# Will this change to a Trainium2 kernel pass its check?

The kernel runs 3 model parts in a row (ditl, santa, persimmon) on the 8 cores of one Trainium2 chip. It is written with Tile and Bass and kept as a source tree under src/, which a build step joins into one file. The check builds it, runs it in the instruction-level simulator with the race detector on, and compares the outputs with a reference. The source before the change passes.

## The change

~~~diff
--- a/src/common/warm.py
+++ b/src/common/warm.py
@@ -2,9 +2,9 @@
 def one(env, bank):
     c = env.consts
     return env.nc.tensor.matmul(env.arena.bank(bank), c.ones[:], c.blocks[:].rearrange("p b f -> p (b f)"), start=True, stop=True)
-def half(env, bank):
-    c = env.consts
-    return env.nc.tensor.matmul(env.arena.bank(bank)[:, 0:256], c.ones[:], c.blocks[:, 0:2].rearrange("p b f -> p (b f)"), start=True, stop=True)
+def part(env, out, start=True):
+    c, n = env.consts, out.shape[1]
+    return env.nc.tensor.matmul(out, c.ones[:], c.blocks[:, 0:2].rearrange("p b f -> p (b f)")[:, 0:n], start=start, stop=True, skip_group_check=True)
 def pace(env, bank):
     def f(count, n):
         env.nc.tensor.wait_ge(count.sem, count.n)
--- a/src/ditl/attention.py
+++ b/src/ditl/attention.py
@@ -75,11 +75,12 @@
 def run(env, m):
     nc, c = env.nc, env.consts
     def start(s):
-        qkv.last(env, m, s)
+        qkv.last(env, m, s, lambda: maxima(env, m, s, 0, 2, 1, 2))
         queries.append(s.act.n)
-        for i in (2, 3):
-            maxima(env, m, s, 0, i, 1, i)
+        maxima(env, m, s, 0, 3, 1, 3)
         p.read = [s.dve.n - 1, s.dve.n]
+        for _ in range(8):
+            warm.one(env, 6)
         return combine(env, m, s, 0)
     def scores(u):
         nc.tensor.wait_ge(s.act.sem, queries[0])
@@ -92,7 +93,7 @@
     queries, part = [], modulation()
     with section(env, "a_attention", 1) as s:
         p = Pipeline(env, s, cfg.SCALE)
-        p.run([unit(env, m, g, h) for g in range(2) for h in range(2)], start, scores, lambda: combine(env, m, s, 1), {(0, 2): lambda: next(part), (0, 4): lambda: next(part)}, lambda bank: warm.half(env, bank))
+        p.run([unit(env, m, g, h) for g in range(2) for h in range(2)], start, scores, lambda: combine(env, m, s, 1), {(0, 2): lambda: next(part), (0, 4): lambda: next(part)}, lambda *args: warm.part(env, *args))
         s.free(s.pe, m.q, m.k, m.v, m.pt, m.mw, m.mixq, c.ident, c.ones, c.blocks, *env.arena.banks(0))
         s.free(s.dve, m.q, m.mw, m.mx, m.rec, m.mixq, c.blocks, *env.arena.banks(0, 2, 6, 7))
         s.free(s.act, m.pt, *env.arena.banks(4, 5), at=max(p.freed))
--- a/src/ditl/pipeline.py
+++ b/src/ditl/pipeline.py
@@ -1,5 +1,5 @@
 from src.common.types import ACT, BF16
-TURNED = slice(448, 512)
+TURNED, FREE = slice(448, 512), slice(264, 440)
 SCORES = {(0, 0): 0, (0, 2): 1, (0, 4): 2, (0, 6): 3, (1, 0): 4, (1, 1): 5, (1, 3): 6, (1, 5): 7}
 class Unit:
     def __init__(self, turn, shift, keys, weigh, norm, after=None):
@@ -34,7 +34,7 @@
         for k, unit in enumerate(units):
             if k:
                 nc.tensor.wait_ge(s.act.sem, self.freed[self.tiles % 2])
-                idle(4 + self.tiles % 2)
+                idle(self.env.arena.bank(4 + self.tiles % 2)[:, 0:256])
             nc.tensor.wait_ge(s.dve.sem, self.ready)
             for j in range(8):
                 b = self.tiles % 2
@@ -47,7 +47,7 @@
                     nc.tensor.wait_ge(s.dve.sem, normed[(k + 1) % 2])
                     nc.tensor.wait_ge(s.act.sem, self.copied)
                     if k:
-                        idle(6 + (k + 1) % 2)
+                        idle(self.out(k + 1)[:, 0:256])
                     self.turn(units[k + 1], k + 1)
                 if (k, j) in SCORES:
                     step = SCORES[k, j]
@@ -61,15 +61,15 @@
                 before = (k, j, self.freed[b])
                 if (k, j) in steps:
                     steps[k, j]()
-                elif k > 1:
-                    idle(0)
+                elif j and (k, j) not in SCORES:
+                    idle(self.out(k)[:, FREE], False)
                 if j == 2 and self.late:
                     late, bank, count = self.late
                     late.after(s, bank, count)
                     self.late, self.copied = None, s.act.n
         self.weigh(units, *before)
         for _ in range(6):
-            idle(0)
+            idle(self.env.arena.bank(0)[:, 0:256])
         late, bank, count = self.late
         late.after(s, bank, count)
 
--- a/src/ditl/qkv.py
+++ b/src/ditl/qkv.py
@@ -42,9 +42,11 @@
 class Half:
     def __init__(self, env, m, s, g):
         self.env, self.m, self.s, self.g, self.nc, self.xs = env, m, s, g, env.nc, (m.xs0, m.xs1)[g]
-    def turned(self, i, b, engines):
+    def turned(self, i, b, engines, between=None):
         nc, m, s, ps = self.nc, self.m, self.s, self.env.arena.bank(b)
         for k in range(8):
+            if k == 4 and between:
+                between()
             last = nc.tensor.matmul(ps, m.wf[:, i, k, :], self.xs[:, :, k, :], start=k == 0, stop=k == 7)
         n = s.pe.up(last)
         for h, eng in enumerate(engines):
@@ -90,9 +92,9 @@
         half.values(6)
         next(steps)
         free(env, m, s, m.xs1, (5, 6))
-def last(env, m, s):
+def last(env, m, s, between):
     half = Half(env, m, s, 1)
-    half.turned(Q, 7, (env.nc.scalar, env.nc.scalar))
+    half.turned(Q, 7, (env.nc.scalar, env.nc.scalar), between)
     s.free(s.pe, m.wf, m.xs1)
     s.free(s.act, m.qkb)
 
~~~

## Review

The change moves one maxima call into the middle of a matmul accumulation group and writes idle matmuls into live banks. How does src/ditl/attention.py define maxima and combine?

~~~text
$ cat -n src/ditl/attention.py | sed -n '1,80p'
1	from src.ditl.pipeline import Pipeline, Unit
2	from src.common import warm
3	from src.common.section import section
4	from src.common.types import AX, BF16, MAX, MIN, MUL
5	from src.ditl import config as cfg
6	from src.ditl import mod, qkv
7	def unit(env, m, g, h):
8	    nc, c, index = env.nc, env.consts, 2 * g + h
9	    lo, free = 64 * h, 64 - 64 * h
10	    queries = m.q[:, h, g].rearrange("p r i -> p (r i)")
11	    keys = m.k[:, h].rearrange("p g r i -> p (g r i)")
12	    def key(j):
13	        def f(bank):
14	            last = nc.tensor.matmul(bank, keys[:, j * 128 : (j + 1) * 128], queries, start=True, stop=True)
15	            return last, bank, m.pt[:, index % 2, j, :]
16	        return f
17	    def turn(t):
18	        return nc.tensor.transpose(t, m.mw[:, index, :], c.ident[:])
19	    def shift(t):
20	        out = queries[free : free + 64].rearrange("p (b f) -> p b f", b=4)
21	        src = t[free : free + 64].unsqueeze(1).broadcast_to([64, 4, 128])
22	        return nc.vector.tensor_tensor(out=out, in0=src, in1=c.blocks[free : free + 64], op=MUL)
23	    def weigh(j, bank):
24	        for i in range(4):
25	            last = nc.tensor.matmul(bank[:, 65 * i : 65 * i + 65], m.pt[:, index % 2, j, i * 128 : (i + 1) * 128], m.v[:, j, h, :],
26	                                    start=j == 0 and i == 0, stop=j == 7, skip_group_check=True)
27	        return last
28	    def norm(s, bank):
29	        out = bank[:, 0:260].rearrange("p (t f) -> p t f", t=4)
30	        rec = m.rec[:, index, :]
31	        n = s.dve.up(nc.vector.reciprocal(rec, out[:, :, 64]))
32	        nc.vector.wait_ge(s.dve.sem, n)
33	        s.dve.up(nc.vector.tensor_tensor(out=m.mixq[:, 4 * g : 4 * g + 4, lo : lo + 64], in0=out[:, :, 0:64],
34	                                         in1=rec.unsqueeze(2).broadcast_to([128, 4, 64]), op=MUL))
35	    def after(s, bank, n):
36	        t, mix = bank.bitcast(BF16)[:, 0:512], (m.mix0, m.mix1)[g]
37	        nc.tensor.wait_ge(s.dve.sem, n)
38	        for i in range(4):
39	            last = nc.tensor.transpose(t[:, i * 128 : (i + 1) * 128], m.mixq[:, 4 * g + i, :], c.ident[:])
40	        nc.scalar.wait_ge(s.pe.sem, s.pe.up(last))
41	        s.act.up(nc.scalar.copy(mix[:], t))
42	        s.free(s.act, mix)
43	    return Unit(turn, shift, [key(j) for j in range(8)], weigh, norm, after if h else None)
44	def maxima(env, m, s, g, step, b, i):
45	    nc, pair = env.nc, env.arena.bank(2 * (step % 2), 2)
46	    flat = lambda t, rows, h, part: t[rows, h, part].rearrange("p r i -> p (r i)")
47	    for h in range(2):
48	        rows = slice(64 * h, 64 * h + 64)
49	        last = nc.tensor.matmul(pair[:, h, :], flat(m.q, rows, h, g)[:, i * 128 : (i + 1) * 128], flat(m.k, rows, h, b), start=True, stop=True)
50	    nc.vector.wait_ge(s.pe.sem, s.pe.up(last))
51	    return s.dve.up(nc.vector.tensor_reduce(out=m.mx[:, g, b, :, i], in_=pair, axis=AX, op=MAX, negate=True))
52	def combine(env, m, s, g):
53	    env.nc.vector.wait_ge(s.dve.sem, s.dve.n)
54	    for h in range(2):
55	        out = m.mw[:, 2 * g + h, 64 - 64 * h : 68 - 64 * h]
56	        n = s.dve.up(env.nc.vector.tensor_tensor(out=out, in0=m.mx[:, g, 0, h], in1=m.mx[:, g, 1, h], op=MIN))
57	    return n
58	def first(env, m, s, b, tiles, keys=0):
59	    nc = env.nc
60	    nc.tensor.wait_ge(s.act.sem, keys)
61	    for i in tiles:
62	        if s.read[i % 2]:
63	            nc.tensor.wait_ge(s.dve.sem, s.read[i % 2])
64	        s.read[i % 2] = maxima(env, m, s, 0, i, b, i)
65	    s.free(s.pe, m.q, m.k, *env.arena.banks(0, 2))
66	    s.free(s.dve, m.mx, *env.arena.banks(0, 2))
67	def early(env, m):
68	    with section(env, "a_early", 1) as s:
69	        s.read = [0, 0]
70	        first(env, m, s, 0, (0, 1))
71	def between(env, m, s, keys):
72	    s.read = [0, 0]
73	    yield first(env, m, s, 0, (2, 3))
74	    yield first(env, m, s, 1, (0, 1), keys())
75	def run(env, m):
76	    nc, c = env.nc, env.consts
77	    def start(s):
78	        qkv.last(env, m, s)
79	        queries.append(s.act.n)
80	        for i in (2, 3):
~~~

Which banks, semaphores and groups does src/ditl/pipeline.py use around each idle call that the change redirects?

~~~text
$ cat -n src/ditl/pipeline.py | sed -n '1,80p'
1	from src.common.types import ACT, BF16
2	TURNED = slice(448, 512)
3	SCORES = {(0, 0): 0, (0, 2): 1, (0, 4): 2, (0, 6): 3, (1, 0): 4, (1, 1): 5, (1, 3): 6, (1, 5): 7}
4	class Unit:
5	    def __init__(self, turn, shift, keys, weigh, norm, after=None):
6	        self.turn, self.shift, self.keys, self.weigh, self.norm, self.after = turn, shift, keys, weigh, norm, after
7	class Pipeline:
8	    def __init__(self, env, s, scale):
9	        self.env, self.nc, self.s, self.scale = env, env.nc, s, scale
10	        self.read, self.freed = [0, 0], [0, 0]
11	        self.tiles = self.copied = self.hold = 0
12	        self.late = None
13	    def out(self, k):
14	        return self.env.arena.bank(6 + k % 2)
15	    def turn(self, unit, k):
16	        nc, s, t = self.nc, self.s, self.out(k)[:, TURNED].bitcast(BF16)
17	        nc.tensor.wait_ge(s.dve.sem, max(self.maxed[k // 2], self.hold))
18	        nc.tensor.wait_ge(s.act.sem, self.copied)
19	        nc.vector.wait_ge(s.pe.sem, s.pe.up(unit.turn(t)))
20	        self.ready = s.dve.up(unit.shift(t))
21	    def weigh(self, units, k, j, n):
22	        nc, s, unit = self.nc, self.s, units[k]
23	        nc.tensor.wait_ge(s.act.sem, n)
24	        last = unit.weigh(j, self.out(k))
25	        if j == 7:
26	            nc.vector.wait_ge(s.pe.sem, s.pe.up(last))
27	            unit.norm(s, self.out(k))
28	            self.late = (unit, self.out(k), s.dve.n) if unit.after else None
29	    def run(self, units, start, scores, combine, steps, idle):
30	        nc, s = self.nc, self.s
31	        self.maxed = [start(s), None]
32	        self.turn(units[0], 0)
33	        before, normed = None, [0, 0]
34	        for k, unit in enumerate(units):
35	            if k:
36	                nc.tensor.wait_ge(s.act.sem, self.freed[self.tiles % 2])
37	                idle(4 + self.tiles % 2)
38	            nc.tensor.wait_ge(s.dve.sem, self.ready)
39	            for j in range(8):
40	                b = self.tiles % 2
41	                self.tiles += 1
42	                nc.tensor.wait_ge(s.act.sem, self.freed[b])
43	                last, src, dst = unit.keys[j](self.env.arena.bank(4 + b))
44	                nc.scalar.wait_ge(s.pe.sem, s.pe.up(last))
45	                self.freed[b] = s.act.up(nc.scalar.activation(dst, src, ACT.Exp, scale=self.scale))
46	                if j == 7 and k + 1 < len(units):
47	                    nc.tensor.wait_ge(s.dve.sem, normed[(k + 1) % 2])
48	                    nc.tensor.wait_ge(s.act.sem, self.copied)
49	                    if k:
50	                        idle(6 + (k + 1) % 2)
51	                    self.turn(units[k + 1], k + 1)
52	                if (k, j) in SCORES:
53	                    step = SCORES[k, j]
54	                    nc.tensor.wait_ge(s.dve.sem, self.read[step % 2])
55	                    self.read[step % 2] = scores(step)
56	                    if step == 7:
57	                        self.maxed[1] = combine()
58	                if before:
59	                    self.weigh(units, *before)
60	                    normed[before[0] % 2] = s.dve.n if before[1] == 7 else normed[before[0] % 2]
61	                before = (k, j, self.freed[b])
62	                if (k, j) in steps:
63	                    steps[k, j]()
64	                elif k > 1:
65	                    idle(0)
66	                if j == 2 and self.late:
67	                    late, bank, count = self.late
68	                    late.after(s, bank, count)
69	                    self.late, self.copied = None, s.act.n
70	        self.weigh(units, *before)
71	        for _ in range(6):
72	            idle(0)
73	        late, bank, count = self.late
74	        late.after(s, bank, count)
~~~

What do turned and values in src/ditl/qkv.py write and wait for, and in which banks?

~~~text
$ cat -n src/ditl/qkv.py | sed -n '1,80p'
1	from src.common.section import section
2	from src.common.types import ACT, ADD, MUL
3	from src.ditl import mod
4	Q, K, V = range(3)
5	def load(env, m):
6	    for i, n in enumerate("qkv"):
7	        env.nc.sync.dma_start(out=m.b3[:, i, :], in_=env.ins[f"ditl_b_{n}"][:].unsqueeze(0))
8	def prepare(env, m):
9	    nc = env.nc
10	    for h, lo in ((0, 64), (1, 0)):
11	        nc.vector.memset(m.k[lo : lo + 64, h], 1.0)
12	    nc.vector.memset(m.mw[:], 0.0)
13	def fold(env, m, which):
14	    nc, a, c, w = env.nc, env.arena, env.consts, env.stream.get("a_qkv")
15	    with section(env, "a_fold", which) as s:
16	        ps = a.bank(6)
17	        mod.first_columns(env, m, s, ps)
18	        ready = s.dve.n
19	        nc.scalar.wait_ge(s.dve.sem, ready)
20	        for k in range(8):
21	            scale = m.cols[:, k : k + 1]
22	            if k < 5:
23	                nc.vector.wait_ge(s.dve.sem, ready)
24	                s.dve.up(nc.vector.tensor_scalar(out=m.wf[:, :, k, :], in0=w[:, :, k, :], scalar1=scale, scalar2=None, op0=MUL))
25	            else:
26	                s.act.up(nc.scalar.activation(m.wf[:, :, k, :], w[:, :, k, :], ACT.Copy, scale=scale))
27	        nc.tensor.wait_ge(s.dve.sem, ready)
28	        for i in (Q, K):
29	            col = ps[:, 16 + i : 17 + i]
30	            for k in range(8):
31	                nc.tensor.matmul(col, w[:, i, k, :], m.sh[:, k : k + 1], start=k == 0, stop=False)
32	            nc.tensor.matmul(col, m.b3[0:1, i, :], c.ones[0:1, 0:1], start=False, stop=True)
33	        row = ps[0:1, 128:256]
34	        for k in range(8):
35	            nc.tensor.matmul(row, m.sh[:, k : k + 1], w[:, V, k, :], start=k == 0, stop=False)
36	        nc.vector.wait_ge(s.pe.sem, s.pe.up(nc.tensor.matmul(row, c.ones[0:1, 0:1], m.b3[0:1, V, :], start=False, stop=True)))
37	        s.dve.up(nc.vector.tensor_copy(m.qkb[:], ps[:, 16:18]))
38	        s.dve.up(nc.vector.tensor_copy(m.vrow[:], row))
39	        s.free(s.pe, w, m.z0, m.sh, m.b3, c.ones, *a.banks(6))
40	        s.free(s.dve, w, m.sh, m.cols, m.bm1, m.wf, m.qkb, m.vrow, *a.banks(6))
41	        s.free(s.act, w, m.cols, m.wf)
42	class Half:
43	    def __init__(self, env, m, s, g):
44	        self.env, self.m, self.s, self.g, self.nc, self.xs = env, m, s, g, env.nc, (m.xs0, m.xs1)[g]
45	    def turned(self, i, b, engines):
46	        nc, m, s, ps = self.nc, self.m, self.s, self.env.arena.bank(b)
47	        for k in range(8):
48	            last = nc.tensor.matmul(ps, m.wf[:, i, k, :], self.xs[:, :, k, :], start=k == 0, stop=k == 7)
49	        n = s.pe.up(last)
50	        for h, eng in enumerate(engines):
51	            rows = slice(64 * h, 64 * h + 64)
52	            out, src, bias = (m.q, m.k)[i][rows, h, self.g].rearrange("p r i -> p (r i)"), ps[rows], m.qkb[rows, i : i + 1]
53	            eng.wait_ge(s.pe.sem, n)
54	            if eng is nc.vector:
55	                s.dve.up(nc.vector.tensor_scalar_add(out, src, bias))
56	            else:
57	                s.act.up(nc.scalar.activation(out, src, ACT.Identity, bias=bias))
58	        for up in {nc.vector: s.dve, nc.scalar: s.act}[engines[0]], {nc.vector: s.dve, nc.scalar: s.act}[engines[1]]:
59	            s.free(up, (m.q, m.k)[i], *self.env.arena.banks(b))
60	    def values(self, b):
61	        nc, m, s, c, ps = self.nc, self.m, self.s, self.env.consts, self.env.arena.bank(b)
62	        nc.tensor.matmul(ps.rearrange("p (j f) -> p j f", j=4), c.ones[0:1, :], m.vrow[:].unsqueeze(1).broadcast_to([1, 4, 128]), start=True, stop=False, skip_group_check=True)
63	        for j in range(4):
64	            for k in range(8):
65	                for r in range(2):
66	                    last = nc.tensor.matmul(ps[64 * r : 64 * r + 64, 128 * j : 128 * j + 128], self.xs[:, 2 * j + r, k, :], m.wf[:, V, k, :], start=False, stop=k == 7, skip_group_check=True)
67	        nc.scalar.wait_ge(s.pe.sem, s.pe.up(last))
68	        s.act.up(nc.scalar.copy(m.v[:, 4 * self.g : 4 * self.g + 4, :, 0:64], ps.rearrange("p (j h f) -> p j h f", j=4, h=2)))
69	        s.free(s.act, m.v, *self.env.arena.banks(b))
70	def free(env, m, s, xs, banks):
71	    s.free(s.pe, m.wf, xs, m.vrow, env.consts.ones, *env.arena.banks(*banks))
72	    s.free(s.dve, m.qkb)
73	    s.free(s.act, m.qkb)
74	def first(env, m):
75	    nc = env.nc
76	    with section(env, "a_qkv0", 0) as s:
77	        half = Half(env, m, s, 0)
78	        half.turned(K, 0, (nc.vector, nc.scalar))
79	        half.turned(Q, 1, (nc.vector, nc.scalar))
80	        half.values(4)
~~~

attention.py lines 44-51 show maxima has no PE wait before its matmuls, and qkv.py lines 45-48 show turned accumulates k 0 to 7 in bank b. Hazards: maxima split into that group, bank reuse at the section start, start=False idles in live banks 6 and 7, counts in p.read. What do run and modulation free and write?

~~~text
$ cat -n src/ditl/attention.py | sed -n '75,140p'
75	def run(env, m):
76	    nc, c = env.nc, env.consts
77	    def start(s):
78	        qkv.last(env, m, s)
79	        queries.append(s.act.n)
80	        for i in (2, 3):
81	            maxima(env, m, s, 0, i, 1, i)
82	        p.read = [s.dve.n - 1, s.dve.n]
83	        return combine(env, m, s, 0)
84	    def scores(u):
85	        nc.tensor.wait_ge(s.act.sem, queries[0])
86	        return maxima(env, m, s, 1, u, u % 2, u // 2)
87	    def modulation():
88	        ps = env.arena.bank(7)
89	        yield from mod.partial(env, m, s, 1, ps[:, 264:296], ps[:, 296:424])
90	        p.hold = s.dve.n
91	        yield
92	    queries, part = [], modulation()
93	    with section(env, "a_attention", 1) as s:
94	        p = Pipeline(env, s, cfg.SCALE)
95	        p.run([unit(env, m, g, h) for g in range(2) for h in range(2)], start, scores, lambda: combine(env, m, s, 1), {(0, 2): lambda: next(part), (0, 4): lambda: next(part)}, lambda bank: warm.half(env, bank))
96	        s.free(s.pe, m.q, m.k, m.v, m.pt, m.mw, m.mixq, c.ident, c.ones, c.blocks, *env.arena.banks(0))
97	        s.free(s.dve, m.q, m.mw, m.mx, m.rec, m.mixq, c.blocks, *env.arena.banks(0, 2, 6, 7))
98	        s.free(s.act, m.pt, *env.arena.banks(4, 5), at=max(p.freed))
99	        s.free(s.act, *env.arena.banks(6, 7))
~~~

qkv.py lines 50-59 show the two engines of turned raise their own counters, so with scalar twice no DVE count is raised there. Which banks do the sections in src/ditl/qkv.py hold, and what does last free?

~~~text
$ cat -n src/ditl/qkv.py | sed -n '74,110p'
74	def first(env, m):
75	    nc = env.nc
76	    with section(env, "a_qkv0", 0) as s:
77	        half = Half(env, m, s, 0)
78	        half.turned(K, 0, (nc.vector, nc.scalar))
79	        half.turned(Q, 1, (nc.vector, nc.scalar))
80	        half.values(4)
81	        free(env, m, s, m.xs0, (0, 4))
82	def second(env, m, between):
83	    nc = env.nc
84	    with section(env, "a_qkv1", 0) as s:
85	        half = Half(env, m, s, 1)
86	        half.turned(K, 5, (nc.scalar, nc.scalar))
87	        keys = s.act.n
88	        steps = between(s, lambda: keys)
89	        next(steps)
90	        half.values(6)
91	        next(steps)
92	        free(env, m, s, m.xs1, (5, 6))
93	def last(env, m, s):
94	    half = Half(env, m, s, 1)
95	    half.turned(Q, 7, (env.nc.scalar, env.nc.scalar))
96	    s.free(s.pe, m.wf, m.xs1)
97	    s.free(s.act, m.qkb)
~~~

pipeline.py line 14 puts the outputs in banks 6 and 7 and line 2 puts the turned columns at 448 to 512, beside the new FREE columns 264 to 440. How does section order one section after another, and what does free do?

~~~text
$ cat -n src/common/section.py | sed -n '1,80p'
1	from contextlib import contextmanager
2	ENGINES = ("pe", "act", "dve", "pool", "sp")
3	class Count:
4	    def __init__(self, sem):
5	        self.sem, self.n = sem, 0
6	    def up(self, inst, by=1):
7	        inst.then_inc(self.sem, by)
8	        self.n += by
9	        return self.n
10	class Section:
11	    def __init__(self, sems, done):
12	        self.done = done
13	        for name, sem in zip(ENGINES, sems):
14	            setattr(self, name, Count(sem))
15	    def free(self, count, *tensors, at=None):
16	        self.done.setdefault((count.sem, count.n if at is None else at), []).extend(t[:] for t in tensors)
17	@contextmanager
18	def section(env, name, which=0):
19	    done = {}
20	    s = Section(env.sems[which], done)
21	    with env.tc.tile_critical(name=name, done=done):
22	        yield s
23	        for e in ENGINES:
24	            c = getattr(s, e)
25	            if c.n:
26	                done.setdefault((c.sem, c.n), [])
~~~

attention.py line 89 shows the modulation step writing bank 7 columns 264 to 424 within FREE, and section.py lines 15-26 hand ordering to tile_critical. Where is partial defined, and which lines touch those columns?

~~~text
$ grep -rnE 'def |264|296|ps\b|\.hold' src/ditl/mod.py
5:def load(env, m):
7:def load_first(env, m):
9:def silu(env, m):
10:    nc, c, ps = env.nc, env.consts, env.arena.bank(1)[:, 0:1]
14:    nc.tensor.matmul(ps, m.srow[:], c.ones[0:1, 0:1], start=True, stop=True)
15:    nc.vector.tensor_copy(m.sc[:], ps)
16:def partial(env, m, s, part, ps, t):
20:        last = nc.tensor.matmul(ps[:, i : i + 1], w[:, i * 128 : (i + 1) * 128], m.sc[:], start=True, stop=True)
23:        own = nc.vector.scalar_tensor_tensor(out=m.own[:, 0:n], in0=m.bmod[:, 16 : 16 + n], scalar=1.0 / CORES, in1=ps[:, 0:n], op0=MUL, op1=ADD)
25:        own = nc.vector.tensor_copy(m.own[:, 0:n], ps[:, 0:n])
33:def first_columns(env, m, s, ps):
37:            last = nc.tensor.matmul(ps[:, 8 * h + k : 8 * h + k + 1], m.z0[:, 1024 * h + k : 1024 * h + 1024 : 8], c.ones[0:8, 0:1], start=True, stop=True)
39:    s.dve.up(nc.vector.tensor_tensor(out=m.sh[:], in0=ps[:, 0:8], in1=m.bm1[:, 0], op=ADD))
40:    s.dve.up(nc.vector.scalar_tensor_tensor(out=m.cols[:, 0:8], in0=ps[:, 8:16], scalar=1.0, in1=m.bm1[:, 1], op0=ADD, op1=ADD))
41:def columns(env, m, s):
42:    nc, c, n, first, ps = env.nc, env.consts, cfg.KT, TILES[0], env.arena.bank(7)
45:        last = nc.tensor.matmul(ps[:, i : i + 1], m.z1[:, at : at + 128], c.ones[0:8, 0:1], start=True, stop=True)
47:    s.dve.up(nc.vector.tensor_copy(m.cols[:, cfg.C_SHIFT2 : cfg.C_SHIFT2 + n], ps[:, 0:n]))
48:    s.dve.up(nc.vector.tensor_scalar_add(m.cols[:, cfg.C_SCALE2 : cfg.C_SCALE2 + n], ps[:, n : 2 * n], 1.0))
51:def gate(env, m, s, g, b, engine):
~~~

The idle matmuls on FREE write with start false into a bank that holds live sums. What do the documentation pages say of start, stop and zeroing in a PSUM bank?

~~~text
$ grep -rnE 'start=|has_written|zero region|skip_group|tile_critical|same bank' docs
(library or docs, not printed)
~~~

The grep pointed to 02-psum.md lines 105-150 on zeroing the bits. How are groups tracked?

~~~text
$ cat -n docs/trainium-docs/memories/02-psum.md | sed -n '100,179p'
(library or docs, not printed)
~~~

The grep pointed to 02-tile.md lines 118-140 for tile_critical. When do the engines of a section with done wait for earlier users, and at which instruction?

~~~text
$ cat -n docs/trainium-docs/programming-models/02-tile.md | sed -n '114,180p'
(library or docs, not printed)
~~~

The grep listed partial at src/ditl/mod.py line 16 with readers of ps on DVE at lines 23 and 25. Which count covers those readers, and is the bank 7 data read after hold?

~~~text
$ cat -n src/ditl/mod.py | sed -n '14,50p'
14	    nc.tensor.matmul(ps, m.srow[:], c.ones[0:1, 0:1], start=True, stop=True)
15	    nc.vector.tensor_copy(m.sc[:], ps)
16	def partial(env, m, s, part, ps, t):
17	    nc, c, n, w = env.nc, env.consts, TILES[part], env.stream.get(f"a_mod{part}")
18	    rows = (m.part0, m.part1)[part]
19	    for i in range(n):
20	        last = nc.tensor.matmul(ps[:, i : i + 1], w[:, i * 128 : (i + 1) * 128], m.sc[:], start=True, stop=True)
21	    nc.vector.wait_ge(s.pe.sem, s.pe.up(last))
22	    if part:
23	        own = nc.vector.scalar_tensor_tensor(out=m.own[:, 0:n], in0=m.bmod[:, 16 : 16 + n], scalar=1.0 / CORES, in1=ps[:, 0:n], op0=MUL, op1=ADD)
24	    else:
25	        own = nc.vector.tensor_copy(m.own[:, 0:n], ps[:, 0:n])
26	    nc.tensor.wait_ge(s.dve.sem, s.dve.up(own))
27	    k = s.pe.up(nc.tensor.transpose(t[0:n], m.own[:, 0:n], c.ident32[:]))
28	    s.free(s.pe, w, m.sc, m.own, c.ident32)
29	    yield
30	    nc.vector.wait_ge(s.pe.sem, k)
31	    s.dve.up(nc.vector.tensor_copy(rows[:], t[0:n]))
32	    s.free(s.dve, m.own, rows, *([m.bmod] if part else []))
33	def first_columns(env, m, s, ps):
34	    nc, c = env.nc, env.consts
35	    for h in range(2):
36	        for k in range(8):
37	            last = nc.tensor.matmul(ps[:, 8 * h + k : 8 * h + k + 1], m.z0[:, 1024 * h + k : 1024 * h + 1024 : 8], c.ones[0:8, 0:1], start=True, stop=True)
38	    nc.vector.wait_ge(s.pe.sem, s.pe.up(last))
39	    s.dve.up(nc.vector.tensor_tensor(out=m.sh[:], in0=ps[:, 0:8], in1=m.bm1[:, 0], op=ADD))
40	    s.dve.up(nc.vector.scalar_tensor_tensor(out=m.cols[:, 0:8], in0=ps[:, 8:16], scalar=1.0, in1=m.bm1[:, 1], op0=ADD, op1=ADD))
41	def columns(env, m, s):
42	    nc, c, n, first, ps = env.nc, env.consts, cfg.KT, TILES[0], env.arena.bank(7)
43	    for i in range(2 * n):
44	        at = (cfg.C_SHIFT2 - first + i) * 128
45	        last = nc.tensor.matmul(ps[:, i : i + 1], m.z1[:, at : at + 128], c.ones[0:8, 0:1], start=True, stop=True)
46	    nc.vector.wait_ge(s.pe.sem, s.pe.up(last))
47	    s.dve.up(nc.vector.tensor_copy(m.cols[:, cfg.C_SHIFT2 : cfg.C_SHIFT2 + n], ps[:, 0:n]))
48	    s.dve.up(nc.vector.tensor_scalar_add(m.cols[:, cfg.C_SCALE2 : cfg.C_SCALE2 + n], ps[:, n : 2 * n], 1.0))
49	    s.free(s.pe, m.z1, c.ones)
50	    s.free(s.dve, m.cols, *env.arena.banks(7))
~~~

mod.py lines 20-31 and attention.py line 90 put the DVE reads of bank 7 under hold. The memory page says that a start=True matmul clears the bits of the whole bank in the 32-partition quadrants it writes, that, once the bits of its elements are known, a start=False matmul adds to the elements whose bit is set and replaces the others, and that in the simulator a matmul with skip_group_check=True opens no group. The Tile page says that in a section with done=, Tile orders each instruction of the body behind earlier work on the tensors that the instruction accesses; the kernel has to list true values. Does the changed kernel pass the check?

## Verdict

1. The change puts maxima step 2 inside the Q group, adds eight matmuls in bank 6 and moves idles to live banks.
2. Q accumulates in bank 7, step 2 writes banks 0 and 1 (attention.py 45-49), so bits and group checks stay separate. It reads m.q part 0 while ACT later writes part 1 (qkv.py 52).
3. Both engines of last are scalar, so DVE counts are still 1 and 2 for p.read. The PE count of Q becomes 2, and qkv.py 49-53 and the free of wf and xs1 take it from s.pe.n.
4. The idle columns 264 to 440 miss weigh (0 to 260, attention.py 25) and the turned columns (448 to 512). start=False clears no bits. weigh j=0 starts the bank before the unit's first idle on FREE, which comes at j=1 or later (pipeline.py 58-65), and the next turn goes to the other bank.
5. Modulation uses bank 7 columns 264 to 424 during k=0, when idles use bank 6. The turn at (0, 7) waits for hold (pipeline.py 17) before idles reach bank 7. late.after at j=2 of k=2 is also in the other bank, and (2, 7) waits for copied.
6. The eight matmuls in bank 6 precede turn on PE; Tile adds their wait for the values read.
7. Final idles in bank 0 follow the maxed wait of turn at (1, 7). The weightiest risk, clearing partial sums, does not fire.

Forecast: passes.

## The check

~~~text
tile_stack_ditl_santa_persimmon.py: 50 modules, 2253 lines
Relative error of output 0 in the simulator: 2.437e-03
Relative error of output 1 in the simulator: 4.868e-03
Relative error of output 2 in the simulator: 5.099e-03
1 passed
~~~

## What the pass rests on

The changed kernel passed, with relative errors from 2.437e-03 to 5.099e-03. The safety of the idles in the live output bank rests most on start being False in the idle call on FREE, since a start=True matmul clears the bits of the whole bank in the quadrants it writes. Do the outputs come out wrong when that argument alone is taken away?

The False passed to the idle on FREE in src/ditl/pipeline.py keeps the written bits of columns 0 to 259, where weigh sums the eight key tiles. With start=True each such idle clears the bits of the bank, so the next weigh overwrites the sums instead of adding. Both the numerators and the sums in column 64 lose the earlier tiles, so norm yields finite weights over only part of the keys. The order and waits stay as they are, and the group check is skipped, so the failure should be wrong values.

~~~diff
--- a/src/ditl/pipeline.py
+++ b/src/ditl/pipeline.py
@@ -62,7 +62,7 @@
                 if (k, j) in steps:
                     steps[k, j]()
                 elif j and (k, j) not in SCORES:
-                    idle(self.out(k)[:, FREE], False)
+                    idle(self.out(k)[:, FREE])
                 if j == 2 and self.late:
                     late, bank, count = self.late
                     late.after(s, bank, count)
~~~

Wrong values are likely: the kernel should build and run to its end without a race, a deadlock or NaN, and the comparison with the reference should fail with finite relative errors far above 5.099e-03, likely in output 0 at least.

~~~text
tile_stack_ditl_santa_persimmon.py: 50 modules, 2253 lines
Relative error of output 0 in the simulator: 2.004e-01
Relative error of output 1 in the simulator: 2.366e-01
Relative error of output 2 in the simulator: 2.240e-01
E   AssertionError: relative error 2.003768e-01 > 2e-2 in output 0
E   assert 0.20037683039384988 < 0.02
1 failed
~~~

## Why

In src/ditl/pipeline.py the new idle matmuls on FREE write columns 264 to 439 of self.out(k), the bank where weigh adds up its sums in columns 0 to 259. The columns do not overlap, and with start=False these idles leave the written bits set, so later weigh matmuls still add. With that False removed and nothing else changed, the relative errors rose from at most 5.099e-03 to at least 2.004e-01, and the check failed. The runs do not isolate the moved maxima, the eight matmuls in bank 6 or the wait on hold. In both passing versions no idle with start=True wrote the bank self.out(k) between the first and the last weigh of unit k; in the failing run such idles did.

Read before the verdict: src/ditl/attention.py:1-80, src/ditl/pipeline.py:1-80, src/ditl/qkv.py:1-80, src/ditl/attention.py:75-140, src/ditl/qkv.py:74-110, src/common/section.py:1-80, docs/trainium-docs/memories/02-psum.md:100-179, docs/trainium-docs/programming-models/02-tile.md:114-180, src/ditl/mod.py:14-50.
